# Will this change to a Trainium2 kernel pass its check?

The kernel runs 3 model parts in a row (unet, rnnt, qwen05) on the 8 cores of one Trainium2 chip. It is written with Tile and Bass and kept as a source tree under src/, which a build step joins into one file. The check builds it, runs it in the instruction-level simulator with the race detector on, and compares the outputs with a reference. The source before the change passes.

## The change

~~~diff
--- a/src/common/exchange.py
+++ b/src/common/exchange.py
@@ -1,20 +1,31 @@
 from contextlib import contextmanager
 GROUPS = [list(range(8))]
+RING = 8
 class Exchange:
     def __init__(self, k):
-        self.k, self.used = k, 0
+        self.k, self.used, self.sent = k, 0, []
     @contextmanager
-    def open(self, outs, sems):
-        with self.k.tc.collective(replica_groups=GROUPS, shared_outs=[t[:] for t in outs], sems=sems) as self.cc:
+    def open(self, outs, moves):
+        with self.k.tc.collective(replica_groups=GROUPS, shared_outs=[t[:] for t in outs], sems=RING + moves) as self.cc:
             yield
-        assert self.used == sems, self.used
+            for i in range(max(0, len(self.sent) - RING), len(self.sent)):
+                self.read(i)
+        assert self.used == moves, self.used
+    def read(self, i):
+        self.cc.wait_inc(self.cc.sems[i % RING], self.k.nc.gpsimd.remote_dma_broadcast_local_sem_inc, acquire_for_writing=[self.sent[i]], block_collective=True)
+    def send(self, dst, src, sem, pattern):
+        if len(self.sent) >= RING:
+            self.read(len(self.sent) - RING)
+        local = self.cc.sems[len(self.sent) % RING]
+        self.sent.append(src)
+        return self.cc.remote_dma_broadcast_einops(dst, src, remote_sem=sem, local_sem=local, **pattern)
     def gather(self, out, in_, pattern, hold=False):
         self.move([(out, in_)], hold, repeat=pattern)
     def scatter(self, out, in_, pattern):
         self.move([(out, in_)], rearrange=pattern)
     def move(self, moves, hold=False, **pattern):
-        sem = self.cc.sems[self.used]
+        sem = self.cc.sems[RING + self.used]
         self.used += 1
-        count = sum(self.cc.remote_dma_broadcast_einops(dst, src, remote_sem=sem, **pattern) for dst, src in moves)
+        count = sum(self.send(dst, src, sem, pattern) for dst, src in moves)
         self.cc.wait_inc(sem, count, acquire=[dst for dst, _ in moves], block_collective=hold)
 
--- a/src/common/stream.py
+++ b/src/common/stream.py
@@ -1,5 +1,5 @@
 from typing import NamedTuple
-RING = 12
+RING = 4
 class Load(NamedTuple):
     tensor: object
     out: object
@@ -14,17 +14,18 @@
     def open(self, inst):
         inst.then_inc(self.gate, 1)
         self.opened += 1
-    def send(self, loads):
+    def send(self, groups):
         done, counts = {}, {}
         with self.tc.tile_critical(done=done):
             if self.opened:
                 self.queue.wait_ge(self.gate, self.opened)
-            for load in loads:
+            for group in groups:
                 sem = self.ring[self.turn % RING]
                 self.turn += 1
                 if counts.get(sem):
                     self.queue.wait_ge(sem, counts[sem])
-                self.queue.dma_start(out=load.out, in_=load.source).then_inc(sem, 16)
-                counts[sem] = counts.get(sem, 0) + 16
-                done.setdefault((sem, counts[sem]), []).append(load.tensor[:])
+                for load in group:
+                    self.queue.dma_start(out=load.out, in_=load.source).then_inc(sem, 16)
+                counts[sem] = counts.get(sem, 0) + 16 * len(group)
+                done[(sem, counts[sem])] = [t[:] for t in {load.tensor.name: load.tensor for load in group}.values()]
 
--- a/src/qwen05/load.py
+++ b/src/qwen05/load.py
@@ -8,15 +8,15 @@
     for j in range(2):
         loads.append(Load(w.q, w.q[:, :, j * 64 : j * 64 + 64], ins["w_q"][i].rearrange(TILES, p=128)[:, :, bass.ds(heads(k) * 64 + 448 * j, 64)]))
     loads += [whole(w.k, ins["w_k"][i].rearrange(TILES, p=128)), whole(w.v, ins["w_v"][i].rearrange(TILES, p=128))]
+    out = []
     for j in range(2):
-        loads.append(Load(w.o, w.o[64 * j : 64 * j + 64, :, :], ins["w_o"][i, 448 * j : 448 * j + 448, :].rearrange("(r d) c -> d r c", d=64)))
-    return loads
+        out.append(Load(w.o, w.o[64 * j : 64 * j + 64, :, :], ins["w_o"][i, 448 * j : 448 * j + 448, :].rearrange("(r d) c -> d r c", d=64)))
+    return [loads, out]
 def mlp(k, w, i):
     ins = k.group("qwen05_")
-    loads = [whole(t, ins[n][i].rearrange(TILES, p=128)) for t, n in ((w.gate, "w_gate"), (w.up, "w_up"))]
-    loads.append(Load(w.down, w.down[:, 0:4, :], ins["w_down"][i, 0:512, :].rearrange("(m p) c -> p m c", p=128)))
-    loads.append(Load(w.down, w.down[0:96, 4, :], ins["w_down"][i, 512:608, :]))
-    return loads
+    groups = [[whole(t, ins[n][i].rearrange(TILES, p=128))] for t, n in ((w.gate, "w_gate"), (w.up, "w_up"))]
+    first = Load(w.down, w.down[:, 0:4, :], ins["w_down"][i, 0:512, :].rearrange("(m p) c -> p m c", p=128))
+    return groups + [[first, Load(w.down, w.down[0:96, 4, :], ins["w_down"][i, 512:608, :])]]
 def vectors(k, p):
     ins, loads = k.group("qwen05_"), []
     for i in range(2):
@@ -26,5 +26,5 @@
         loads.append(Load(p.bv, p.bv[:, i, :], ins["b_v"][i].partition_broadcast(128)))
     for n, (name, i) in enumerate((("g_a", 0), ("g_m", 0), ("g_a", 1), ("g_m", 1))):
         loads.append(Load(p.gains, p.gains[:, n, :], ins[name][i].partition_broadcast(32)))
-    return loads + [whole(t, ins[n][:, :].rearrange("(i p) c -> p i c", p=128)) for t, n in zip(p.angles, ("cos", "sin"))]
+    return [loads + [whole(t, ins[n][:, :].rearrange("(i p) c -> p i c", p=128)) for t, n in zip(p.angles, ("cos", "sin"))]]
 
--- a/src/rnnt/load.py
+++ b/src/rnnt/load.py
@@ -11,10 +11,10 @@
     for i, n in enumerate(("b_o", "b_mdown")):
         loads.append(Load(p.bias, p.bias[:, i, :], ins[n][:].partition_broadcast(64)))
     loads += [whole(t, ins[n][:, :]) for t, n in zip(p.hc, ("h0", "c0"))]
-    return loads + matrix(p.w_in, ins["w_in"])
+    return [loads, matrix(p.w_in, ins["w_in"])]
 def second(k, p):
-    return matrix(p.w_back, k.group("rnnt_")["w_back"])
+    return [matrix(p.w_back, k.group("rnnt_")["w_back"])]
 def third(k, p):
     ins = k.group("rnnt_")
-    return [x for w, n in ((p.w_o, "w_o"), (p.w_up, "w_mup"), (p.w_down, "w_mdown")) for x in matrix(w, ins[n])]
+    return [matrix(w, ins[n]) for w, n in ((p.w_o, "w_o"), (p.w_up, "w_mup"), (p.w_down, "w_mdown"))]
 
--- a/src/unet/heads.py
+++ b/src/unet/heads.py
@@ -7,11 +7,11 @@
 def items(p):
     own = [item(p, p.q[:, t * 128 : t * 128 + 128], p.k, 0, p.mix[t][:]) for t in range(6)]
     rows = [slice(j * cf.HEAD, (j + 1) * cf.HEAD) for j in range(2)]
-    return own + [item(p, p.q2[x, :], p.k2[x, :], cf.HEAD * (j + 1), p.mix2[:, x]) for j, x in enumerate(rows)]
+    return own + [item(p, p.q2[x, :], p.k2[x, :], cf.HEAD * (j + 1), p.last[:, x]) for j, x in enumerate(rows)]
 def run(k, p):
     pairs = k.arena.pairs
     pe = [p.q, p.k, p.q2, p.k2, p.v, k.c.ident, *p.p, *p.pt, *pairs]
-    with order.section(k, pe=pe, act=[*pairs[:3], p.soft, *p.p, *p.pt], dve=[*pairs, p.soft, *p.pt, p.mix2]) as s:
+    with order.section(k, pe=pe, act=[*pairs[:3], p.soft, *p.p, *p.pt], dve=[*pairs, p.soft, *p.pt, p.last]) as s:
         counts = attend.run(k, s, items(p), p.p, p.pt, p.soft, None)
         for t in range(6):
             s.finished(s.dve, counts[t], p.mix[t])
--- a/src/unet/leave.py
+++ b/src/unet/leave.py
@@ -4,10 +4,10 @@
 from src.unet import config as cf
 def run(k, p):
     nc, banks, pairs = k.nc, k.arena.banks, k.arena.pairs
-    pe, n = [p.mixes, p.mix2, p.mixt, p.wo, p.y, k.c.ident, *pairs[:2]], cf.MINE
+    pe, n = [p.mixes, p.last, p.mixt, p.wo, p.y, k.c.ident, *pairs[:2]], cf.MINE
     with order.section(k, pe=pe, dve=[p.mixt, p.resid, p.y, p.yrows, *pairs[:2]]) as s:
         pairs_of_heads = [p.mixes[:, 2 * r : 2 * r + 2, :].rearrange("t r d -> t (r d)") for r in range(4)]
-        s.dve.wait(s.pe, s.pe.up(turn.blocks(k, banks(0), [*pairs_of_heads, p.mix2[:]], n)))
+        s.dve.wait(s.pe, s.pe.up(turn.blocks(k, banks(0), [*pairs_of_heads, p.last[:]], n)))
         s.pe.wait(s.dve, s.dve.up(nc.vector.tensor_copy(p.mixt[:].rearrange("p r t -> p (r t)"), turn.view(banks(0), 128, 5 * n))))
         for m in range(5):
             mm = matmul.accumulate(k, banks(2)[:, m * n : m * n + n], ((p.wo[:, r, m * 128 : m * 128 + 128], p.mixt[:, r, :]) for r in range(5)))
--- a/src/unet/load.py
+++ b/src/unet/load.py
@@ -4,12 +4,11 @@
 TILES = "(p k) c -> p k c"
 def first(k, p):
     ins = k.group("unet_")
-    loads = [whole(p.xs, ins["x"][:, :].rearrange("(n p) c -> p n c", n=6))]
-    for i, n in enumerate(cf.GAINS):
-        loads.append(Load(p.rows, p.rows[i : i + 1, :], ins[n][0:1, :] if n == "time" else ins[n][:].unsqueeze(0)))
-    return loads + [whole(p.w1, ins["w_c1"][:, :, :].rearrange("j (p k) c -> p j k c", k=cf.KT))]
+    rows = [Load(p.rows, p.rows[i : i + 1, :], ins[n][0:1, :] if n == "time" else ins[n][:].unsqueeze(0)) for i, n in enumerate(cf.GAINS)]
+    x = whole(p.xs, ins["x"][:, :].rearrange("(n p) c -> p n c", n=6))
+    return [[x], rows, [whole(p.w1, ins["w_c1"][:, :, :].rearrange("j (p k) c -> p j k c", k=cf.KT))]]
 def second(k, p):
-    return [whole(p.w2, k.group("unet_")["w_c2"][:, :, :].rearrange("j (p k) c -> p j k c", k=cf.KT))]
+    return [[whole(p.w2, k.group("unet_")["w_c2"][:, :, :].rearrange("j (p k) c -> p j k c", k=cf.KT))]]
 def third(k, p):
     ins = k.group("unet_")
     own, last = bass.ds(k.pid * cf.HEAD, cf.HEAD), slice(cf.LAST, cf.C)
@@ -18,8 +17,9 @@
     loads.append(Load(p.bv, p.bv[:, 0:64], ins["b_v"][own].partition_broadcast(128)))
     loads.append(Load(p.bv, p.bv[:, 64:192], ins["b_v"][last].partition_broadcast(128)))
     parts = ((p.wqk, 0, "w_q", own), (p.wqk, 64, "w_k", own), (p.wk2, 0, "w_k", last), (p.wq2, 0, "w_q", last), (p.wv, 0, "w_v", own), (p.wv, 64, "w_v", last))
+    weights = []
     for w, at, n, cols in parts:
         src = ins[n][:, :].rearrange(TILES, k=cf.KT)[:, :, cols]
-        loads.append(Load(w, w[:, :, at : at + src.shape[-1]], src))
-    return loads + [whole(p.wo, ins["w_o"][:, :].rearrange("(r p) c -> p r c", p=128))]
+        weights.append(Load(w, w[:, :, at : at + src.shape[-1]], src))
+    return [loads, weights, [whole(p.wo, ins["w_o"][:, :].rearrange("(r p) c -> p r c", p=128))]]
 
--- a/src/unet/plan.py
+++ b/src/unet/plan.py
@@ -27,7 +27,7 @@
         self.p = [put(f"u_p{i}", [128, 768], BF16) for i in range(2)]
         self.pt = [put(f"u_pt{i}", [128, 768], BF16) for i in range(2)]
         self.soft = put("u_soft", [128, 8, 4], F32)
-        self.mix, self.mix2 = [put(f"u_mix{t}", [128, 64], BF16) for t in range(6)], put("u_mix2", [96, 128], BF16)
+        self.mix, self.last = [put(f"u_mix{t}", [128, 64], BF16) for t in range(6)], put("u_last", [96, 128], BF16)
         self.mixes, self.mixt = put("u_mixes", [96, 8, 64], BF16), put("u_mixt", [128, 5, 96], BF16)
         self.resid = put("u_resid", [128, 5, 96], F32)
         self.slots = k.arena.region("unet slots")("u_slots", [96, 8, 640], BF16)
~~~

## Review

The change alters the semaphore ring of the loads, adds local semaphores to the collectives, and renames mix2 to last in the unet. Which parts of the stream class in src/common/stream.py does the change leave alone: the queue, the gate, the turn counter, and who owns the ring semaphores?

~~~text
$ cat -n src/common/stream.py | sed -n '1,29p'
1	from typing import NamedTuple
2	RING = 12
3	class Load(NamedTuple):
4	    tensor: object
5	    out: object
6	    source: object
7	def whole(tensor, source):
8	    return Load(tensor, tensor[:], source)
9	class Stream:
10	    def __init__(self, k):
11	        self.tc, self.queue = k.tc, k.nc.sync
12	        self.ring = [k.tc.alloc_semaphore(f"load{i}") for i in range(RING)]
13	        self.gate, self.opened, self.turn = k.tc.alloc_semaphore("gate"), 0, 0
14	    def open(self, inst):
15	        inst.then_inc(self.gate, 1)
16	        self.opened += 1
17	    def send(self, loads):
18	        done, counts = {}, {}
19	        with self.tc.tile_critical(done=done):
20	            if self.opened:
21	                self.queue.wait_ge(self.gate, self.opened)
22	            for load in loads:
23	                sem = self.ring[self.turn % RING]
24	                self.turn += 1
25	                if counts.get(sem):
26	                    self.queue.wait_ge(sem, counts[sem])
27	                self.queue.dma_start(out=load.out, in_=load.source).then_inc(sem, 16)
28	                counts[sem] = counts.get(sem, 0) + 16
29	                done.setdefault((sem, counts[sem]), []).append(load.tensor[:])
~~~

The stream owns its ring, sets counts to zero in each send and passes a done map to tile_critical; the exchange takes its semaphores from the collective. Which library file defines the collective of Tile and its wait_inc with acquire_for_writing?

~~~text
$ grep -rnE 'def wait_inc|acquire_for_writing|remote_dma_broadcast_local_sem_inc|class TileCollective' lib/concourse
(library or docs, not printed)
~~~

The search for wait_inc pointed to lib/concourse/tile.py, lines 603 to 801, with the local semaphore at 647 and acquire_for_writing at 742. What does a send with a local semaphore require, and how may its semaphore be used again?

~~~text
$ cat -n lib/concourse/tile.py | sed -n '603,682p'
(library or docs, not printed)
~~~

A local semaphore leaves Tile with no record that a source has been read until its wait is traced, so a write of the source, or of a tile on its bytes, traced before the eighth later send is the largest hazard; further hazards are semaphore count, stream order and leftover mix2. Where are the moves, which sources do they name, and which unet lines use mix2?

~~~text
$ grep -rnE 'x\.(gather|scatter|move)\(|mix2|u_last|norm\.send|hold=' src
src/qwen05/down.py:12:    k.x.scatter(h.parts[i][:], h.part[i][:], "R (S s) c -> S (R s) c")
src/qwen05/norm.py:34:        k.x.gather(out[:], h.h[16 * i : 16 * i + 16, :], "R s c -> S (R s) c")
src/qwen05/finish.py:2:    k.x.gather(h.slots[:], h.h[:], "R t c -> S t R c")
src/qwen05/heads.py:23:        norm.send(k, other.h)
src/qwen05/heads.py:24:    k.x.move([(h.mixes[16 * t : 16 * t + 16, :, :], h.mix[t][:]) for t in (1, 0)], rearrange="R (S s) d -> S s R d")
src/common/exchange.py:11:    def gather(self, out, in_, pattern, hold=False):
src/common/exchange.py:15:    def move(self, moves, hold=False, **pattern):
src/rnnt/down.py:25:    k.x.gather(p.slots[:], p.yout[:], "R t c -> S t R c")
src/unet/plan.py:30:        self.mix, self.mix2 = [put(f"u_mix{t}", [128, 64], BF16) for t in range(6)], put("u_mix2", [96, 128], BF16)
src/unet/leave.py:7:    pe, n = [p.mixes, p.mix2, p.mixt, p.wo, p.y, k.c.ident, *pairs[:2]], cf.MINE
src/unet/leave.py:10:        s.dve.wait(s.pe, s.pe.up(turn.blocks(k, banks(0), [*pairs_of_heads, p.mix2[:]], n)))
src/unet/leave.py:22:    k.x.gather(p.slots[:], p.yrows[:], "R t c -> S t R c", hold=True)
src/unet/heads.py:10:    return own + [item(p, p.q2[x, :], p.k2[x, :], cf.HEAD * (j + 1), p.mix2[:, x]) for j, x in enumerate(rows)]
src/unet/heads.py:14:    with order.section(k, pe=pe, act=[*pairs[:3], p.soft, *p.p, *p.pt], dve=[*pairs, p.soft, *p.pt, p.mix2]) as s:
src/unet/heads.py:18:    k.x.move([(p.mixes[16 * t : 16 * t + 16, :, :], p.mix[t][:]) for t in range(6)], rearrange="R (S s) d -> S s R d")
src/unet/norms.py:15:        k.x.gather(out[:], p.h[t :: cf.KT, :], "R p t -> S (R p) t")
src/unet/norms.py:47:    k.x.scatter(p.resid_d[:, :], p.res[:], "R c S t -> S (R c) t")
~~~

The unet, the first of the three parts in the row, is taken first. What does src/unet/norms.py send, and what does it write afterwards?

~~~text
$ cat -n src/unet/norms.py | sed -n '1,48p'
1	from concourse import mybir
2	from src.common import columns
3	from src.common import fill
4	from src.common import groupnorm
5	from src.common import order
6	from src.common import turn
7	from src.unet import config as cf
8	ALU, ACTF = mybir.AluOpType, mybir.ActivationFunctionType
9	def halves(t):
10	    return [t[:, 0 : cf.HALF], t[:, cf.HALF : cf.T]]
11	def banks(pair):
12	    return [pair[0:80, b, 0 : cf.HALF] for b in range(2)]
13	def send(k, p, n):
14	    for t, out in enumerate(p.every[n % 2]):
15	        k.x.gather(out[:], p.h[t :: cf.KT, :], "R p t -> S (R p) t")
16	    fill.run(k, k.arena.pairs[3], p.xs, cf.FILL[n])
17	def open_section(k, p, source, turned=()):
18	    small = [*p.norm, k.arena.pairs[3], k.c.groups, k.c.centers]
19	    return order.section(k, pe=[*small, *turned], dve=[*small, *source], pool=[p.w, k.c.neg_half], act=[p.w, *source])
20	def first(k, p):
21	    pair = k.arena.pairs[0]
22	    ps = turn.view(pair[:, 0, :], 80, cf.T)
23	    with open_section(k, p, [pair, p.pend], [p.rows, k.c.ident]) as s:
24	        groupnorm.stats(k, s, halves(ps), p)
25	        s.dve.wait(s.dve, columns.to_columns(k, s, p.cols[:], p.rows[:], 7))
26	        s.dve.up(k.nc.vector.tensor_add(p.pend[:], p.col["b_c1c"], p.col["time"]))
27	        groupnorm.run(k, s, halves(ps), halves(p.h), p, p.col["g_r1"], p.col["b_r1"], ACTF.Silu, 7)
28	    send(k, p, 0)
29	    with order.section(k, dve=[pair, p.x]) as s:
30	        s.dve.up(k.nc.vector.tensor_copy(p.x[:], ps))
31	def second(k, p, pair):
32	    with open_section(k, p, [pair, p.pend]) as s:
33	        groupnorm.stats(k, s, banks(pair), p)
34	        groupnorm.run(k, s, banks(pair), halves(p.h), p, p.col["g_r2"], p.col["b_r2"], ACTF.Silu, 7, pending=p.pend[:])
35	    send(k, p, 1)
36	def third(k, p, pair):
37	    with open_section(k, p, [p.x, pair, p.res]) as s:
38	        for part, conv in zip(halves(p.x), banks(pair)):
39	            s.dve.up(k.nc.vector.scalar_tensor_tensor(out=part, in0=conv, scalar=p.col["b_c2c"], in1=part, op0=ALU.add, op1=ALU.add))
40	        s.dve.own()
41	        groupnorm.stats(k, s, halves(p.x), p)
42	        groupnorm.run(k, s, halves(p.x), halves(p.h), p, p.col["g_at"], p.col["b_at"], ACTF.Identity, 7)
43	        s.act.up(k.nc.scalar.activation(
44	            out=p.res[:].rearrange("c r (n s) -> c n r s", s=16), in_=p.x[:].rearrange("c (n r s) -> c n r s", n=6, s=16),
45	            func=ACTF.Identity, bias=p.col["b_o"], scale=1.0))
46	    send(k, p, 2)
47	    k.x.scatter(p.resid_d[:, :], p.res[:], "R c S t -> S (R c) t")
48	    k.nc.sync.dma_start(out=p.resid[:], in_=p.resid_d[:, :].rearrange("(k p) t -> p k t", p=128))
~~~

src/unet/norms.py writes p.h in first, second and third, each followed by five gathers of p.h; sends 0 to 4 are first waited for from send 8 on, which is traced after the p.h write of second. The p.h write of second could be ordered behind sends 0 to 4 if a completed arrival on the same core proved that the source had been read. Which lines of the simulator model the reads of a broadcast, its local increment and its remote increments for the race detector?

~~~text
$ grep -rnE '[Bb]roadcast.*(sem|race|read|source)|local_sem|remote_sem.*(race|clock|inc)' lib/concourse/bass_interp.py
(library or docs, not printed)
~~~

The write of p.h in second goes through groupnorm.run. Which engine writes the h tile in src/common/groupnorm.py, and does any line wait for the earlier gathers of it?

~~~text
$ cat -n src/common/groupnorm.py | sed -n '1,34p'
1	from concourse import mybir
2	from src.common import roots
3	ALU = mybir.AluOpType
4	EPS = 1e-6
5	def stats(k, s, parts, t):
6	    for i, part in enumerate(parts):
7	        s.dve.up(k.nc.vector.bn_stats(out=t.stats[:, i, :], in_=part))
8	def run(k, s, parts, outs, t, gain, bias, func, bank, pending=None):
9	    nc, v, w, dve = k.nc, k.nc.vector, t.w, s.dve
10	    def then(inst):
11	        dve.wait(dve, dve.up(inst))
12	    mean, var, shifted, scale, shift, dev, spread, root = (w[:, i : i + 1] for i in range(8))
13	    ps = k.arena.banks(bank)
14	    dve.own()
15	    then(v.bn_aggr(out=w[:, 0:2], in_=t.stats[:, 0 : len(parts), :]))
16	    if pending is not None:
17	        then(v.tensor_add(mean, mean, pending))
18	    s.pe.wait(dve, dve.n)
19	    dve.wait(s.pe, s.pe.up(nc.tensor.matmul(ps[0:80, 0:1], lhsT=k.c.centers[:], rhs=mean, start=True, stop=True)))
20	    then(v.tensor_copy(dev, ps[0:80, 0:1]))
21	    s.pe.wait(dve, dve.up(v.scalar_tensor_tensor(out=var, in0=dev, scalar=dev, in1=var, op0=ALU.mult, op1=ALU.add)))
22	    done = s.pe.up(nc.tensor.matmul(ps[0:80, 1:2], lhsT=k.c.groups[:], rhs=var, start=True, stop=True))
23	    then(v.tensor_sub(shifted, mean, dev))
24	    if pending is not None:
25	        then(v.tensor_sub(shifted, shifted, pending))
26	    dve.wait(s.pe, done)
27	    s.pool.wait(dve, dve.up(v.tensor_scalar(out=spread, in0=ps[0:80, 1:2], scalar1=EPS, scalar2=None, op0=ALU.add)))
28	    dve.wait(s.pool, roots.inverse(k, s, root, spread))
29	    then(v.tensor_mul(scale, root, gain))
30	    n = dve.up(v.scalar_tensor_tensor(out=shift, in0=shifted, scalar=scale, in1=bias, op0=ALU.mult, op1=ALU.subtract, reverse1=True))
31	    s.act.wait(dve, n)
32	    for part, out in zip(parts, outs):
33	        n = s.act.up(nc.scalar.activation(out=out, in_=part, func=func, scale=scale, bias=shift))
34	    s.finished(s.act, n, t.h)
~~~

The sections list their tiles per engine, and p.h is not in the lists of src/unet/norms.py that were printed. What does src/common/order.py do for a tile that a section does not list?

~~~text
$ cat -n src/common/order.py | sed -n '1,31p'
1	from contextlib import contextmanager
2	class Line:
3	    def __init__(self, tc, engine, name):
4	        self.engine, self.sem, self.n = engine, tc.alloc_semaphore(name), 0
5	    def up(self, inst):
6	        inst.then_inc(self.sem, 1)
7	        self.n += 1
8	        return self.n
9	    def wait(self, other, n):
10	        if n > 0:
11	            self.engine.wait_ge(other.sem, n)
12	    def own(self):
13	        self.wait(self, self.n)
14	class Lines:
15	    def __init__(self, tc):
16	        nc = tc.nc
17	        self.pe, self.act, self.dve = Line(tc, nc.tensor, "pe"), Line(tc, nc.scalar, "act"), Line(tc, nc.vector, "dve")
18	        self.pool = Line(tc, nc.gpsimd, "pool")
19	        self.early = []
20	    def finished(self, line, n, *tensors):
21	        self.early.append((line, n, tensors))
22	@contextmanager
23	def section(k, **uses):
24	    done, lines = {}, k.lines
25	    lines.early = []
26	    for name in uses:
27	        getattr(lines, name).n = 0
28	    with k.tc.tile_critical(done=done):
29	        yield lines
30	        for line, n, tensors in [(getattr(lines, e), getattr(lines, e).n, t) for e, t in uses.items()] + lines.early:
31	            done.setdefault((line.sem, n), []).extend(t[:] for t in tensors)
~~~

src/common/groupnorm.py writes t.h on the scalar engine at line 33 and only marks it finished at line 34; no line of that listing waits for a gather. The search for the simulator's broadcast model pointed to lib/concourse/bass_interp.py line 2943, where a message carries local_sem_id. What does a broadcast message do there with its source and its local semaphore?

~~~text
$ cat -n lib/concourse/bass_interp.py | sed -n '2900,2970p'
(library or docs, not printed)
~~~

The simulator lines hand the source group with its local semaphore and done value to the race detector (lines 2937 to 2946 of bass_interp.py). The case of the unet hangs on what orders the p.h write behind the gathers from p.h. Where do the conv and layer files use p.every, and where do the layer's stages call the norms?

~~~text
$ grep -rnE 'every|norms\.|during|\.h\b|wait' src/unet
src/unet/layer.py:7:def run(k, p, during):
src/unet/layer.py:10:    norms.first(k, p)
src/unet/layer.py:11:    conv.run(k, p.w1, p.every[0], pairs[0])
src/unet/layer.py:12:    during("conv1")
src/unet/layer.py:13:    norms.second(k, p, pairs[0])
src/unet/layer.py:14:    conv.run(k, p.w2, p.every[1], pairs[1])
src/unet/layer.py:15:    during("conv2")
src/unet/layer.py:16:    norms.third(k, p, pairs[1])
src/unet/layer.py:19:    during("project")
src/unet/layer.py:21:    during("heads")
src/unet/project.py:8:def own_positions(k, s, p, every):
src/unet/project.py:11:        src = every[t][:].rearrange("p (n r s) -> p n r s", r=8, s=16)[:, :, bass.ds(pid, 1), :]
src/unet/project.py:14:    nc, v, pairs, every = k.nc, k.nc.vector, k.arena.pairs, p.every[0]
src/unet/project.py:15:    pe = [p.qrows, k.c.ident, p.wqk, p.wk2, p.wq2, p.wv, p.mine, *every, *pairs]
src/unet/project.py:17:    with order.section(k, pe=pe, act=act, dve=[pairs[0], *pairs[2:], p.k, p.v, p.qcols, p.bq8, p.bv], pool=[p.mine, *every]) as s:
src/unet/project.py:19:        s.dve.wait(s.dve, turned)
src/unet/project.py:21:        s.act.wait(s.dve, s.dve.up(v.tensor_scalar_mul(p.bq8[:, 1:2], p.qcols[:, 2:3], 0.125)))
src/unet/project.py:22:        own_positions(k, s, p, every)
src/unet/project.py:26:                    mm = nc.tensor.matmul(pair[:, b, 0 : cf.HALF], lhsT=w[:, t, :], rhs=every[t][:, b * cf.HALF : (b + 1) * cf.HALF], start=t == 0, stop=t == cf.KT - 1)
src/unet/project.py:32:        s.act.wait(s.pe, own)
src/unet/project.py:34:        s.dve.wait(s.pe, own)
src/unet/project.py:36:        s.act.wait(s.pe, both)
src/unet/project.py:42:                mm = matmul.accumulate(k, ps[:, r * 192 : r * 192 + 192], ((every[t][:, at : at + 128], p.wv[:, t, :]) for t in range(cf.KT)))
src/unet/project.py:43:            s.dve.wait(s.pe, s.pe.up(mm))
src/unet/project.py:47:        s.pe.wait(s.pool, s.pool.n)
src/unet/project.py:48:        s.pe.wait(s.dve, turned)
src/unet/project.py:49:        s.act.wait(s.pe, s.pe.up(matmul.accumulate(k, ps, ((p.wq2[:, t, :], p.mine[:, t, :]) for t in range(cf.KT)))))
src/unet/plan.py:20:        self.h = put("u_h", [80, 768], BF16)
src/unet/plan.py:22:        self.every = [[place(f"u_every{n}{t}", [128, 768], BF16) for t in range(5)] for n, place in enumerate(gathers)]
src/unet/plan.py:37:        self.shared = [*self.every[0], *self.every[1], self.resid_d, self.mixes, self.slots]
src/unet/leave.py:10:        s.dve.wait(s.pe, s.pe.up(turn.blocks(k, banks(0), [*pairs_of_heads, p.mix2[:]], n)))
src/unet/leave.py:11:        s.pe.wait(s.dve, s.dve.up(nc.vector.tensor_copy(p.mixt[:].rearrange("p r t -> p (r t)"), turn.view(banks(0), 128, 5 * n))))
src/unet/leave.py:14:        s.dve.wait(s.pe, s.pe.up(mm))
src/unet/leave.py:18:        s.pe.wait(s.dve, done)
src/unet/leave.py:19:        s.dve.wait(s.pe, s.pe.up(turn.blocks(k, banks(1), [p.y[:, m, :] for m in range(5)], 128)))
src/unet/norms.py:14:    for t, out in enumerate(p.every[n % 2]):
src/unet/norms.py:15:        k.x.gather(out[:], p.h[t :: cf.KT, :], "R p t -> S (R p) t")
src/unet/norms.py:25:        s.dve.wait(s.dve, columns.to_columns(k, s, p.cols[:], p.rows[:], 7))
src/unet/norms.py:27:        groupnorm.run(k, s, halves(ps), halves(p.h), p, p.col["g_r1"], p.col["b_r1"], ACTF.Silu, 7)
src/unet/norms.py:34:        groupnorm.run(k, s, banks(pair), halves(p.h), p, p.col["g_r2"], p.col["b_r2"], ACTF.Silu, 7, pending=p.pend[:])
(41 lines in all)
~~~

src/unet/layer.py lines 10 to 13 put the conv from every[0] between the first gathers and the p.h write of second, so an arrival precedes that write. Which result does the check give for the changed kernel, with the p.h write of second as the weighing risk?

## Verdict

1. The change gives each send a local_sem from eight slots, waits for send i when send i+8 is traced (for the last eight sends, at the end of open), groups loads on four semaphores, and renames mix2.
2. Rename: the grep over src shows mix2 in src/unet/plan.py 30, leave.py 7 and 10, heads.py 10 and 14; the diff changes each. Closed.
3. Stream: keys are per group, and the wait on a reused semaphore stays. Blocking is likely harmless; semaphore limits were not read, so that part is open.
4. Exchange counts: each send is waited for once, before its slot is reused or, for the last eight, at the end. Closed by the diff.
5. Source reuse: src/unet/norms.py line 28 issues sends 0 to 4 from p.h. second writes p.h again (line 34, scalar engine in src/common/groupnorm.py line 33), traced before sends 5 to 9. The wait for send 0 is traced at send 8. Before, Tile tracked completion and made the write wait. With local_sem, tile.py lines 636 to 641 leave the completion to the kernel, so no wait covers it. third repeats this for sends 5 to 9.
6. The conv of every[0] proves arrivals on the writing core, not that its reads for seven peers ended. The detector's rule for an own arrival stays open. This risk weighs most: likely a data race on u_h.

Forecast: data race.

## The check

~~~text
tile_stack_unet_rnnt_qwen05.py: 50 modules, 1290 lines
E   concourse.bass_interp.WorkerRaceCondition: Worker process crashed during simulation: 1 (exit code 1), 2 (exit code 1), 3 (exit code 1), 4 (exit code 1), 5 (exit code 1), 6 (exit code 1), 7 (exit code 1), 8 (exit code 1)
E   Worker 1 raised bass_rust.RaceCondition: Single-core race (core 0)
E   WRITE(timed_kernel/u_h_129) without proper synchronization with prior op READ(timed_kernel/u_h_129) that updates collective_0_88 to 16, but this WRITE only waited on collective_0_88 >= 0. The prior op reads the source of core 0's remote-DMA group 1: 8 of 8 directions arrived; core 0 semaphore 118: arrival value 2, this WRITE is ordered after 16; core 7 semaphore 118: arrival value 2, this WRITE is ordered after 0; core 2 semaphore 118: arrival value 2, this WRITE is ordered after 0; core 3 semaphore 118: arrival value 4, this WRITE is ordered after 0; core 1 semaphore 118: arrival value 2, this WRITE is ordered after 0; core 6 semaphore 118: arrival value 2, this WRITE is ordered after 0; core 4 semaphore 118: arrival value 2, this WRITE is ordered after 0; core 5 semaphore 118: arrival value 4, this WRITE is ordered after 0 (semaphore values counted in increments since the start of the program).
E   Prior Instruction I-352 :  PL RemoteDMABroadcastHostgenTriggerAnt wait:S[monotonic_255]>=R[Pool_monotonic_255_cnt] out=[dt.bfloat16@timed_kernel/u_every00_130_set:[[768, 128], [1, 768]]] in=[dt.bfloat16@timed_kernel/u_h_129_set:[[3840, 16], [1, 768]]] contiguous_bytes=1536 remote_sem=118 remote_sem_name=collective_8_88 local_sem_update=SyncUpdate(sync_type='semaphore', id=110, ant_name='collective_0_88', update_mode='sem-add-imm', update_value=16, update_reg=None) src_stride_d=0 src_stride_i=1310720 src_stride_j=0 dst_stride_s=4194304 dst_stride_i=262144 dst_stride_j=0 dim_i=16 dim_j=1 dst_shared=False cce=0 cce_dtype=0 replica_group_size=8 port_peer_only=False  layer=timed_kernel
E   Current Instruction I-485 : ACT Activation wait:S[Pool_88]>=8 out=[dt.bfloat16@timed_kernel/u_h_129_set:[[768, 80], [1, 384]]] in=[dt.float32@banks0_set:[[1024, 80], [1, 384]], dt.float32@timed_kernel/u_w_127_set+4:[[8, 80], [1, 1]], dt.float32@timed_kernel/u_w_127_set+3:[[8, 80], [1, 1]], 0] func=ActivationFunctionType.Silu  update:S[act]++1 layer=timed_kernel
E   Prior READ AP: PhysicalAccessPattern(ap=[[3840, 16], [1, 768]], offset=0, dtype=dt.bfloat16, dynamic_ap_info=None, memref='timed_kernel/u_h_129', memsetref='timed_kernel/u_h_129_set', shape_register=None, bass_ap=None)
E   Current WRITE AP: PhysicalAccessPattern(ap=[[768, 80], [1, 384]], offset=0, dtype=dt.bfloat16, dynamic_ap_info=None, memref='timed_kernel/u_h_129', memsetref='timed_kernel/u_h_129_set', shape_register=None, bass_ap=None)
E   Shadow view of prior READ:67
E   Shadow view of current WRITE:61
E   Prior Instruction Traceback:
E     File "test_sim_stack_unet_rnnt_qwen05.py", line 1161, in test_tile_stack_unet_rnnt_qwen05
E       _rtest()
E     File "test_sim_stack_unet_rnnt_qwen05.py", line 867, in test_tile_stack_unet_rnnt_qwen05
E       _ret = tile_stack_unet_rnnt_qwen05_kernel(tc, ins, outs)
E     File "src/main.py:6, in tile_stack_unet_rnnt_qwen05_kernel
E       schedule__run(tc, ins, outs)
E     File "src/schedule.py:41, in schedule__run
E       unet_layer__run(k, u, in_unet)
E     File "src/unet/layer.py:10, in unet_layer__run
E       unet_norms__first(k, p)
E     File "src/unet/norms.py:28, in unet_norms__first
E       unet_norms__send(k, p, 0)
E     File "src/unet/norms.py:15, in unet_norms__send
E       k.x.gather(out[:], p.h[t :: unet_config__KT, :], "R p t -> S (R p) t")
E     File "src/common/exchange.py:23, in gather
E       self.move([(out, in_)], hold, repeat=pattern)
E     File "src/common/exchange.py:29, in move
E       count = sum(self.send(dst, src, sem, pattern) for dst, src in moves)
E     File "src/common/exchange.py:29, in <genexpr>
E       count = sum(self.send(dst, src, sem, pattern) for dst, src in moves)
E     File "src/common/exchange.py:21, in send
E       return self.cc.remote_dma_broadcast_einops(dst, src, remote_sem=sem, local_sem=local, **pattern)
E     File "concourse/tile.py", line 989, in remote_dma_broadcast_einops
E     File "concourse/bass.py", line 830, in remote_dma_broadcast_einops
E   Current Instruction Traceback:
E     File "test_sim_stack_unet_rnnt_qwen05.py", line 1161, in test_tile_stack_unet_rnnt_qwen05
E       _rtest()
E     File "test_sim_stack_unet_rnnt_qwen05.py", line 867, in test_tile_stack_unet_rnnt_qwen05
...
E     File "src/common/groupnorm.py:33, in common_groupnorm__run
E       n = s.act.up(nc.scalar.activation(out=out, in_=part, func=func, scale=scale, bias=shift))
E   caused by RuntimeError: in instruction I-485: OpDebugInfo(OpDebugInfoData { op_name: None, tensorizer_id: None, filename: Some("tile_stack_unet_rnnt_qwen05.py"), lineno: Some(1024), bass_funcname: Some("common_groupnorm__run"), kernel_name: Some("test_tile_stack_unet_rnnt_qwen05:timed_kernel"), 
E   (The other workers' errors are in this exception's `raised`, and on stderr.)
1 failed
~~~

## Finding the cause

The run names a write of u_h at src/common/groupnorm.py 33 that waited for 0 on collective_0_88, against the read of the first gather. Which tiles of src/rnnt/plan.py lie on the bytes of the unet sources u_res and u_mix, whose waits are traced just as late, and where is yout?

~~~text
$ cat -n src/rnnt/plan.py | sed -n '1,33p'
1	from src.common.arena import BF16, F32
2	from src.rnnt.config import VECTORS
3	COUNT = sum(n for _, n in VECTORS)
4	class Plan:
5	    def __init__(self, k):
6	        put = k.arena.region("rnnt weights")
7	        self.w_in, self.w_back = put("r_win", [128, 5, 2560], BF16), put("r_wback", [128, 5, 2560], BF16)
8	        self.w_o = put("r_wo", [128, 5, 640], BF16)
9	        self.w_up, self.w_down = put("r_wup", [128, 5, 1280], BF16), put("r_wdown", [128, 10, 640], BF16)
10	        put = k.arena.region("rnnt vectors")
11	        self.rows, self.cols = put("r_rows", [COUNT, 128], BF16), put("r_cols", [128, COUNT], F32)
12	        self.bias = put("r_bias", [64, 2, 640], BF16)
13	        self.hc = [put("r_h0", [16, 640], BF16), put("r_c0", [16, 640], BF16)]
14	        put = k.arena.region("rnnt rows")
15	        self.yrows, self.yout = put("r_yrows", [64, 640], BF16), put("r_yout", [64, 640], BF16)
16	        put = k.arena.region("rnnt work")
17	        self.state0, self.cell = put("r_state0", [128, 80], BF16), put("r_cell", [128, 80], F32)
18	        self.drive = put("r_drive", [128, 4, 20, 16], F32)
19	        self.sig, self.sigo = put("r_sig", [128, 160], F32), put("r_sigo", [128, 80], F32)
20	        self.cand, self.out = put("r_cand", [128, 80], F32), put("r_out", [128, 80], F32)
21	        self.fc, self.ig = put("r_fc", [128, 80], F32), put("r_ig", [128, 80], F32)
22	        self.trail = put("r_trail", [128, 5, 64], BF16)
23	        self.xb, self.x1 = put("r_xb", [64, 2, 320], F32), put("r_x1", [64, 2, 320], F32)
24	        self.stats, self.mv, self.w = put("r_stats", [64, 2, 6], F32), put("r_mv", [64, 2], F32), put("r_w", [64, 4], F32)
25	        self.sums = put("r_sums", [64, 2], F32)
26	        self.hn, self.h = put("r_hn", [64, 640], BF16), put("r_h", [128, 5, 64], BF16)
27	        self.hid = put("r_hid", [128, 10, 64], BF16)
28	        self.slots = k.arena.region("rnnt slots")("r_slots", [64, 8, 640], BF16)
29	        self.shared = [self.slots]
30	        at, self.col = 0, {}
31	        for name, n in VECTORS:
32	            self.col[name] = self.cols[:, at : at + n]
33	            at += n
~~~

The sends of the unet end with the gather of yrows. What does src/unet/leave.py do around that gather, and where could the remaining reads of u_res and u_mix be waited for before the rnnt stage writes?

~~~text
$ cat -n src/unet/leave.py | sed -n '1,22p'
1	from src.common import matmul
2	from src.common import order
3	from src.common import turn
4	from src.unet import config as cf
5	def run(k, p):
6	    nc, banks, pairs = k.nc, k.arena.banks, k.arena.pairs
7	    pe, n = [p.mixes, p.last, p.mixt, p.wo, p.y, k.c.ident, *pairs[:2]], cf.MINE
8	    with order.section(k, pe=pe, dve=[p.mixt, p.resid, p.y, p.yrows, *pairs[:2]]) as s:
9	        pairs_of_heads = [p.mixes[:, 2 * r : 2 * r + 2, :].rearrange("t r d -> t (r d)") for r in range(4)]
10	        s.dve.wait(s.pe, s.pe.up(turn.blocks(k, banks(0), [*pairs_of_heads, p.last[:]], n)))
11	        s.pe.wait(s.dve, s.dve.up(nc.vector.tensor_copy(p.mixt[:].rearrange("p r t -> p (r t)"), turn.view(banks(0), 128, 5 * n))))
12	        for m in range(5):
13	            mm = matmul.accumulate(k, banks(2)[:, m * n : m * n + n], ((p.wo[:, r, m * 128 : m * 128 + 128], p.mixt[:, r, :]) for r in range(5)))
14	        s.dve.wait(s.pe, s.pe.up(mm))
15	        flat = "p m t -> p (m t)"
16	        done = s.dve.up(nc.vector.tensor_add(p.y[:].rearrange(flat), banks(2)[:, 0 : 5 * n], p.resid[:].rearrange(flat)))
17	        s.finished(s.dve, done, p.y)
18	        s.pe.wait(s.dve, done)
19	        s.dve.wait(s.pe, s.pe.up(turn.blocks(k, banks(1), [p.y[:, m, :] for m in range(5)], 128)))
20	        s.dve.up(nc.vector.tensor_copy(p.yrows[:], turn.view(banks(1), n, cf.C)))
21	def send(k, p):
22	    k.x.gather(p.slots[:], p.yrows[:], "R t c -> S t R c", hold=True)
~~~

The gather of yout is issued from src/rnnt/down.py. How are yout and the sums written there, and what follows before the send?

~~~text
$ cat -n src/rnnt/down.py | sed -n '1,25p'
1	from concourse import mybir
2	from src.common import matmul
3	from src.common import order
4	from src.rnnt import config as cf
5	ACTF = mybir.ActivationFunctionType
6	def run(k, p, halves):
7	    nc, pair, xs = k.nc, k.arena.pairs[0], [h.x for h in halves]
8	    with order.section(k, pe=[p.w_down, p.hid, pair], dve=[pair, p.xb, p.yrows, *xs], act=[p.sums, p.hn, p.yrows], pool=[*xs, p.yrows]) as s:
9	        outs = [pair[0 : cf.ROWS, b, 0 : cf.HALF] for b in range(2)]
10	        done = [s.pe.up(mm) for mm in matmul.wide(k, outs, p.w_down, p.hid, cf.UP, cf.HALF)]
11	        for b in range(2):
12	            s.dve.wait(s.pe, done[b])
13	            n = s.dve.up(nc.vector.tensor_add(p.yrows[:, b * cf.HALF : (b + 1) * cf.HALF], outs[b], p.xb[:, b, :]))
14	        for line in (s.act, s.dve, s.pool):
15	            line.wait(s.dve, n)
16	        for i, cols in enumerate((slice(0, 640), slice(0, 256))):
17	            s.act.up(nc.scalar.activation(out=p.hn[:, cols], in_=p.yrows[:, cols], func=ACTF.Square, accum_out=p.sums[:, i : i + 1]))
18	            s.act.own()
19	        for x, at in zip(xs, (0, 32)):
20	            s.dve.up(nc.vector.tensor_copy(x[:, 0:640], p.yrows[at : at + 32, :]))
21	            s.pool.up(nc.gpsimd.tensor_copy(x[:, 640:896], p.yrows[at : at + 32, 0:256]))
22	def send(k, p):
23	    with order.section(k, dve=[p.yrows, p.yout]) as s:
24	        s.dve.up(k.nc.vector.tensor_copy(p.yout[:], p.yrows[:]))
25	    k.x.gather(p.slots[:], p.yout[:], "R t c -> S t R c")
~~~

The qwen gathers send h.h, which is rewritten by each norm. In src/qwen05/norm.py, what does the write of h.h follow?

~~~text
$ cat -n src/qwen05/norm.py | sed -n '1,43p'
1	from concourse import mybir
2	from src.common import order
3	from src.common import roots
4	from src.qwen05 import config as cf
5	ALU, ACTF = mybir.AluOpType, mybir.ActivationFunctionType
6	def squares(k, s, h, ready):
7	    for b in range(2):
8	        cols = slice(b * cf.WIDE, (b + 1) * cf.WIDE)
9	        s.act.wait(s.dve, ready[b])
10	        s.act.up(k.nc.scalar.activation(out=h.sq[:, cols], in_=h.x[:, cols], func=ACTF.Square, accum_out=h.norm[:, b : b + 1]))
11	class Beside:
12	    def __init__(self, k, p, h, gain):
13	        self.k, self.p, self.h, self.gain = k, p, h, gain
14	        self.act, self.dve, self.pool = [], [h.x, h.norm, p.gains], [h.norm, k.c.neg_half]
15	    def step(self, s, step):
16	        v, h, n = self.k.nc.vector, self.h, self.h.norm
17	        if step == 1:
18	            s.dve.wait(s.dve, s.dve.up(v.tensor_scalar(out=n[:, 2:3], in0=n[:, 0:1], scalar1=1.0 / cf.C, scalar2=cf.EPS, op0=ALU.mult, op1=ALU.add)))
19	            s.pool.wait(s.dve, s.dve.up(v.tensor_scalar(out=n[:, 3:4], in0=n[:, 1:2], scalar1=1.0 / cf.C, scalar2=n[:, 2:3], op0=ALU.mult, op1=ALU.add)))
20	            self.rooted = roots.inverse(self.k, s, n[:, 4:5], n[:, 3:4])
21	        elif step == 2:
22	            s.dve.wait(s.pool, self.rooted)
23	            done = s.dve.up(v.scalar_tensor_tensor(out=h.h[:], in0=h.x[:], scalar=n[:, 4:5], in1=self.p.gains[:, self.gain, :], op0=ALU.mult, op1=ALU.mult))
24	            s.finished(s.dve, done, h.h)
25	class Nothing:
26	    dve = pool = ()
27	    def step(self, s, step):
28	        pass
29	def section(k, other, pe, act, dve):
30	    pool = {"pool": other.pool} if other.pool else {}
31	    return order.section(k, pe=pe, act=act, dve=[*dve, *other.dve], **pool)
32	def send(k, h):
33	    for i, out in enumerate(h.hrows):
34	        k.x.gather(out[:], h.h[16 * i : 16 * i + 16, :], "R s c -> S (R s) c")
35	def run(k, p, h, gain, sums=None):
36	    alone = Beside(k, p, h, gain)
37	    with order.section(k, dve=alone.dve + ([sums] if sums else []), pool=alone.pool) as s:
38	        if sums:
39	            at = cf.ROWS * h.g
40	            s.dve.wait(s.dve, s.dve.up(k.nc.vector.tensor_copy(h.norm[:, 0:2], sums[at : at + cf.ROWS, :])))
41	        for step in (1, 2):
42	            alone.step(s, step)
43	    send(k, h)
~~~

The offset of yout in rnnt rows follows from the literal shapes in src/rnnt/plan.py; those of the qwen tiles likely depend on sizes such as ROWS, C and HALF. Which values does src/qwen05/config.py give for them?

~~~text
$ grep -rnE = src/qwen05/config.py
1:T = 512
2:C = 896
3:KT = 7
4:HALF = 256
5:ROWS = 32
6:WIDE = 448
7:HEAD = 64
8:HEADS = 7
9:HID = 608
10:HT = ((0, 128), (128, 128), (256, 128), (384, 128), (512, 96))
11:EPS = 1e-6
12:MASKED = -(2.0**100)
~~~

The heads of one half send the other half's h.h and then the mixes. In which order does src/qwen05/heads.py write the mixes, the other half's norm and the sends?

~~~text
$ cat -n src/qwen05/heads.py | sed -n '1,24p'
1	from src.common import attend
2	from src.common import order
3	from src.qwen05 import config as cf
4	from src.qwen05 import norm
5	def items(p, h):
6	    out = []
7	    for n in range(4):
8	        j, t = n % 2, h.tiles[1 - n // 2]
9	        rows, own = slice(j * cf.HEAD, (j + 1) * cf.HEAD), 128 * (t % 2 + 1)
10	        keys = [(0, cf.HALF * f.g, f.k[rows, :]) for f in p.halves[: h.g]] + [(0, cf.HALF * h.g, h.k[rows, 0:own])]
11	        values = [p.halves[r // 2].v[:, r % 2, rows] for r in range(t + 1)]
12	        out.append(attend.Item(q=h.q[rows, t % 2 * 128 : t % 2 * 128 + 128], keys=keys, shape=(1, 128 * (t + 1)), masked=True, values=values, out=h.mix[t % 2][:, rows]))
13	    return out
14	def run(k, p, h, other=norm.Nothing()):
15	    pairs = k.arena.pairs
16	    known = [x for f in p.halves[: h.g + 1] for x in (f.k, f.v)]
17	    pe = [h.q, *known, p.mask, k.c.ident, *p.p, *p.pt, *pairs]
18	    with norm.section(k, other, pe, [*pairs[:3], h.soft, *p.p, *p.pt], [*pairs, h.soft, *p.pt]) as s:
19	        done = attend.run(k, s, items(p, h), p.p, p.pt, h.soft, p.mask[:], other.step)
20	        for t in range(2):
21	            s.finished(s.dve, done[3 - 2 * t], h.mix[t])
22	    if other.pool:
23	        norm.send(k, other.h)
24	    k.x.move([(h.mixes[16 * t : 16 * t + 16, :, :], h.mix[t][:]) for t in (1, 0)], rearrange="R (S s) d -> S s R d")
~~~

The order in src/qwen05 likely puts each later write of h.h behind peers' data that follow their receipt; r_yout lies in rnnt rows, while r_hn, r_h and r_hid overlap u_res, whose wait is traced only at the eighth later send. Where is the send of src/unet/leave.py issued relative to the rnnt stage?

~~~text
$ grep -rnE 'leave\.|heads\.run|unet_leave|def (steps|mlp|run|send)' src
src/qwen05/down.py:4:def run(k, h, w, i):
src/qwen05/norm.py:32:def send(k, h):
src/qwen05/norm.py:35:def run(k, p, h, gain, sums=None):
src/qwen05/layer.py:11:def run(k, p, weights, sums, during):
src/qwen05/layer.py:23:        heads.run(k, p, a)
src/qwen05/layer.py:27:        heads.run(k, p, b, norm.Beside(k, p, a, 2 * i + 1))
src/qwen05/project.py:6:def run(k, p, h, w):
src/qwen05/mixed.py:6:def run(k, h, w):
src/qwen05/columns.py:5:def run(k, h):
src/qwen05/fold.py:4:def run(k, p, h, last=False):
src/qwen05/up.py:6:def run(k, p, h, w, tiles):
src/qwen05/finish.py:1:def run(k, h):
src/qwen05/load.py:15:def mlp(k, w, i):
src/qwen05/heads.py:14:def run(k, p, h, other=norm.Nothing()):
src/schedule.py:13:def run(tc, ins, outs):
src/common/stream.py:17:    def send(self, groups):
src/common/fill.py:2:def run(k, pair, w, count):
src/common/exchange.py:16:    def send(self, dst, src, sem, pattern):
src/common/groupnorm.py:8:def run(k, s, parts, outs, t, gain, bias, func, bank, pending=None):
src/common/attend.py:14:def run(k, s, items, p, pt, soft, mask, beside=lambda s, step: None):
src/rnnt/drive.py:6:def run(k, p, x, xrows):
src/rnnt/down.py:6:def run(k, p, halves):
src/rnnt/down.py:22:def send(k, p):
src/rnnt/first.py:5:def run(k, p):
src/rnnt/lstm.py:17:def run(k, p):
src/rnnt/layer.py:9:def steps(k, p, y, yrows):
src/rnnt/layer.py:13:def mlp(k, p, halves, during):
src/rnnt/layer.py:20:def send(k, p):
src/rnnt/project.py:7:def run(k, p):
src/rnnt/up.py:7:def run(k, p):
src/unet/layer.py:7:def run(k, p, during):
src/unet/layer.py:20:    heads.run(k, p)
src/unet/layer.py:22:    leave.run(k, p)
src/unet/layer.py:23:    leave.send(k, p)
src/unet/project.py:13:def run(k, p):
src/unet/leave.py:5:def run(k, p):
src/unet/leave.py:21:def send(k, p):
src/unet/conv.py:3:def run(k, w, h, pair):
src/unet/enter.py:3:def run(k, p):
src/unet/heads.py:11:def run(k, p):
(41 lines in all)
~~~

In the changed exchange, read takes an index and the ring waits eight sends late. Which lines of src/common/exchange.py hold this?

~~~text
$ cat -n src/common/exchange.py | sed -n '1,31p'
1	from contextlib import contextmanager
2	GROUPS = [list(range(8))]
3	RING = 8
4	class Exchange:
5	    def __init__(self, k):
6	        self.k, self.used, self.sent = k, 0, []
7	    @contextmanager
8	    def open(self, outs, moves):
9	        with self.k.tc.collective(replica_groups=GROUPS, shared_outs=[t[:] for t in outs], sems=RING + moves) as self.cc:
10	            yield
11	            for i in range(max(0, len(self.sent) - RING), len(self.sent)):
12	                self.read(i)
13	        assert self.used == moves, self.used
14	    def read(self, i):
15	        self.cc.wait_inc(self.cc.sems[i % RING], self.k.nc.gpsimd.remote_dma_broadcast_local_sem_inc, acquire_for_writing=[self.sent[i]], block_collective=True)
16	    def send(self, dst, src, sem, pattern):
17	        if len(self.sent) >= RING:
18	            self.read(len(self.sent) - RING)
19	        local = self.cc.sems[len(self.sent) % RING]
20	        self.sent.append(src)
21	        return self.cc.remote_dma_broadcast_einops(dst, src, remote_sem=sem, local_sem=local, **pattern)
22	    def gather(self, out, in_, pattern, hold=False):
23	        self.move([(out, in_)], hold, repeat=pattern)
24	    def scatter(self, out, in_, pattern):
25	        self.move([(out, in_)], rearrange=pattern)
26	    def move(self, moves, hold=False, **pattern):
27	        sem = self.cc.sems[RING + self.used]
28	        self.used += 1
29	        count = sum(self.send(dst, src, sem, pattern) for dst, src in moves)
30	        self.cc.wait_inc(sem, count, acquire=[dst for dst, _ in moves], block_collective=hold)
~~~

The p.h writes of second and third are traced from src/unet/layer.py. What comes between the convs, the norms, the heads and the end of that stage?

~~~text
$ cat -n src/unet/layer.py | sed -n '1,23p'
1	from src.unet import conv
2	from src.unet import enter
3	from src.unet import heads
4	from src.unet import leave
5	from src.unet import norms
6	from src.unet import project
7	def run(k, p, during):
8	    pairs = k.arena.pairs
9	    enter.run(k, p)
10	    norms.first(k, p)
11	    conv.run(k, p.w1, p.every[0], pairs[0])
12	    during("conv1")
13	    norms.second(k, p, pairs[0])
14	    conv.run(k, p.w2, p.every[1], pairs[1])
15	    during("conv2")
16	    norms.third(k, p, pairs[1])
17	    k.table("Exp")
18	    project.run(k, p)
19	    during("project")
20	    heads.run(k, p)
21	    during("heads")
22	    leave.run(k, p)
23	    leave.send(k, p)
~~~

src/unet/layer.py 10 to 16 puts the p.h writes of second and third before the local waits for the gathers just sent, and lines 22 and 23 end the stage, before the rnnt stage writes r_hn, r_h and r_hid over u_res. Does waiting for all sends still open before second, before third and after the last unet gather make the run pass?

The message names ACT Activation I-485 (src/common/groupnorm.py 33, called by second) writing u_h while the read of the first gather (src/unet/norms.py 15) must raise collective_0 to 16; the write waited for 0. The change passes local_sem at src/common/exchange.py 21, so Tile no longer tracks the end of that read. The read is announced only by line 18, when the eighth later send is traced. first sends five times, then second writes u_h, so send 0 is announced at send 8, after the write. third repeats this for sends 5 to 9. The scatter of u_res, send 15, is likewise announced at send 23, after the unet stage, although u_res starts 13920 bytes into unet work and r_hn spans bytes 13760 to 15040 of rnnt work, both at 109 KB.

~~~diff
--- a/src/common/exchange.py
+++ b/src/common/exchange.py
@@ -3,19 +3,22 @@
 RING = 8
 class Exchange:
     def __init__(self, k):
-        self.k, self.used, self.sent = k, 0, []
+        self.k, self.used, self.sent, self.done = k, 0, [], 0
     @contextmanager
     def open(self, outs, moves):
         with self.k.tc.collective(replica_groups=GROUPS, shared_outs=[t[:] for t in outs], sems=RING + moves) as self.cc:
             yield
-            for i in range(max(0, len(self.sent) - RING), len(self.sent)):
-                self.read(i)
+            self.settle()
         assert self.used == moves, self.used
-    def read(self, i):
+    def settle(self):
+        while self.done < len(self.sent):
+            self.read()
+    def read(self):
+        i, self.done = self.done, self.done + 1
         self.cc.wait_inc(self.cc.sems[i % RING], self.k.nc.gpsimd.remote_dma_broadcast_local_sem_inc, acquire_for_writing=[self.sent[i]], block_collective=True)
     def send(self, dst, src, sem, pattern):
-        if len(self.sent) >= RING:
-            self.read(len(self.sent) - RING)
+        if len(self.sent) - self.done >= RING:
+            self.read()
         local = self.cc.sems[len(self.sent) % RING]
         self.sent.append(src)
         return self.cc.remote_dma_broadcast_einops(dst, src, remote_sem=sem, local_sem=local, **pattern)
--- a/src/unet/leave.py
+++ b/src/unet/leave.py
@@ -20,4 +20,5 @@
         s.dve.up(nc.vector.tensor_copy(p.yrows[:], turn.view(banks(1), n, cf.C)))
 def send(k, p):
     k.x.gather(p.slots[:], p.yrows[:], "R t c -> S t R c", hold=True)
+    k.x.settle()
 
--- a/src/unet/norms.py
+++ b/src/unet/norms.py
@@ -29,11 +29,13 @@
     with order.section(k, dve=[pair, p.x]) as s:
         s.dve.up(k.nc.vector.tensor_copy(p.x[:], ps))
 def second(k, p, pair):
+    k.x.settle()
     with open_section(k, p, [pair, p.pend]) as s:
         groupnorm.stats(k, s, banks(pair), p)
         groupnorm.run(k, s, banks(pair), halves(p.h), p, p.col["g_r2"], p.col["b_r2"], ACTF.Silu, 7, pending=p.pend[:])
     send(k, p, 1)
 def third(k, p, pair):
+    k.x.settle()
     with open_section(k, p, [p.x, pair, p.res]) as s:
         for part, conv in zip(halves(p.x), banks(pair)):
             s.dve.up(k.nc.vector.scalar_tensor_tensor(out=part, in0=conv, scalar=p.col["b_c2c"], in1=part, op0=ALU.add, op1=ALU.add))
~~~

The check likely passes. The writes of u_h and of the rnnt tiles over u_res then follow announced local waits, each send is still waited for once, and the later qwen writes are likely ordered by peers' data that follow receipt. A remaining race would likely name a qwen source.

~~~text
tile_stack_unet_rnnt_qwen05.py: 50 modules, 1296 lines
Relative error of output 0 in the simulator: 2.676e-03
Relative error of output 1 in the simulator: 3.648e-03
Relative error of output 2 in the simulator: 4.122e-03
1 passed
~~~

The fix was run again with one part left out at a time (lines of the changed kernel):
- src/common/exchange.py:6: needed; without it: E   AttributeError: 'common_exchange__Exchange' object has no attribute 'done'
- src/common/exchange.py:11: needed; without it: E   TypeError: common_exchange__Exchange.read() takes 1 positional argument but 2 were given
- src/common/exchange.py:14: needed; without it: E   AttributeError: 'common_exchange__Exchange' object has no attribute 'settle'
- src/common/exchange.py:17: needed; without it: E   TypeError: common_exchange__Exchange.read() takes 1 positional argument but 2 were given
- src/unet/leave.py:23: not needed, the check passes without it.
- src/unet/norms.py:32: needed; without it: E   concourse.bass_interp.WorkerRaceCondition: Worker process crashed during simulation: 1 (exit code 1), 2 (exit code 1), 3 (exit code 1), 4 (exit code 1), 5 (exit code 1), 6 (exit code 1), 7 (exit c
- src/unet/norms.py:37: needed; without it: E   concourse.bass_interp.WorkerRaceCondition: Worker process crashed during simulation: 1 (exit code 1), 3 (exit code 1), 5 (exit code 1), 6 (exit code 1), 7 (exit code 1), 8 (exit code 1)

What is left of the fix, which passes:

~~~diff
--- a/src/common/exchange.py
+++ b/src/common/exchange.py
@@ -3,19 +3,22 @@
 RING = 8
 class Exchange:
     def __init__(self, k):
-        self.k, self.used, self.sent = k, 0, []
+        self.k, self.used, self.sent, self.done = k, 0, [], 0
     @contextmanager
     def open(self, outs, moves):
         with self.k.tc.collective(replica_groups=GROUPS, shared_outs=[t[:] for t in outs], sems=RING + moves) as self.cc:
             yield
-            for i in range(max(0, len(self.sent) - RING), len(self.sent)):
-                self.read(i)
+            self.settle()
         assert self.used == moves, self.used
-    def read(self, i):
+    def settle(self):
+        while self.done < len(self.sent):
+            self.read()
+    def read(self):
+        i, self.done = self.done, self.done + 1
         self.cc.wait_inc(self.cc.sems[i % RING], self.k.nc.gpsimd.remote_dma_broadcast_local_sem_inc, acquire_for_writing=[self.sent[i]], block_collective=True)
     def send(self, dst, src, sem, pattern):
-        if len(self.sent) >= RING:
-            self.read(len(self.sent) - RING)
+        if len(self.sent) - self.done >= RING:
+            self.read()
         local = self.cc.sems[len(self.sent) % RING]
         self.sent.append(src)
         return self.cc.remote_dma_broadcast_einops(dst, src, remote_sem=sem, local_sem=local, **pattern)
--- a/src/unet/norms.py
+++ b/src/unet/norms.py
@@ -29,11 +29,13 @@
     with order.section(k, dve=[pair, p.x]) as s:
         s.dve.up(k.nc.vector.tensor_copy(p.x[:], ps))
 def second(k, p, pair):
+    k.x.settle()
     with open_section(k, p, [pair, p.pend]) as s:
         groupnorm.stats(k, s, banks(pair), p)
         groupnorm.run(k, s, banks(pair), halves(p.h), p, p.col["g_r2"], p.col["b_r2"], ACTF.Silu, 7, pending=p.pend[:])
     send(k, p, 1)
 def third(k, p, pair):
+    k.x.settle()
     with open_section(k, p, [p.x, pair, p.res]) as s:
         for part, conv in zip(halves(p.x), banks(pair)):
             s.dve.up(k.nc.vector.scalar_tensor_tensor(out=part, in0=conv, scalar=p.col["b_c2c"], in1=part, op0=ALU.add, op1=ALU.add))
~~~

## Why

The change gives each send in src/common/exchange.py a local_sem, whose wait is traced at the eighth later send or, for the last eight, at the end. In src/unet/norms.py, first gathers u_h five times; second rewrites u_h (src/common/groupnorm.py line 33) before any of those waits is traced. The race detector reported that write against the first gather's read, which raises collective_0_88 to 16; the write waited for 0. With settle in second and third the check passed; leaving either out brought back a WorkerRaceCondition. The settle in src/unet/leave.py was not needed. The runs do not separate settle's acquire_for_writing from its block_collective.

In these runs, rewriting u_h with its gathers' local waits untraced ended in a race; tracing them before each rewrite held, as did sends without local_sem before the change.

Read before the verdict: src/common/stream.py:1-29, lib/concourse/tile.py:603-682, src/unet/norms.py:1-48, src/common/groupnorm.py:1-34, src/common/order.py:1-31, lib/concourse/bass_interp.py:2900-2970.
